# Will this change to a Trainium2 kernel pass its check?

The kernel runs 3 model parts in a row (lintf, moonenc, read2) on the 8 cores of one Trainium2 chip. It is written with Tile and Bass and kept as a source tree under src/, which a build step joins into one file. The check builds it, runs it in the instruction-level simulator with the race detector on, and compares the outputs with a reference. The source before the change passes.

## The change

~~~diff
--- a/src/common/arena.py
+++ b/src/common/arena.py
@@ -16,7 +16,7 @@
     "lintf.sums": (5, 6, 7, 5),
     "lintf.qkv": (2, 3), "lintf.heads": 5,
     "lintf.rows": 4,
-    "lintf.scores": 6, "lintf.state": 7,
+    "lintf.scores": (6, 2), "lintf.state": 7,
     "lintf.mix": (0, 1, 4),
     "lintf.project": (2, 3), "lintf.norm2": (0, 1),
     "lintf.up": (0, 1, 2, 3, 4, 5, 6, 7), "lintf.down": (0, 1, 2, 3),
--- a/src/lintf/attend.py
+++ b/src/lintf/attend.py
@@ -95,8 +95,8 @@
     scores.keep(k, t, 2)
     qkv.rows(k, t, 5)
     scores.keep(k, t, 3)
+    mix.divide(k, t, 0)
     scores.keep(k, t, 4)
-    mix.divide(k, t, 0)
     scores.keep(k, t, 5)
     mix.divide(k, t, 1)
     mix.divide(k, t, 2)
--- a/src/lintf/scores.py
+++ b/src/lintf/scores.py
@@ -1,18 +1,18 @@
 from src.common.arena import PSUM
 from src.common.core import Alu
-from src.lintf.config import HEAD
-BANK, STATE = PSUM["lintf.scores"], PSUM["lintf.state"]
+from src.lintf.config import HEAD, TILES
+BANKS, STATE = PSUM["lintf.scores"], PSUM["lintf.state"]
 PAIRS = 2
 def multiply(k, t, i):
     nc, odd = k.nc, i % 2
     nc.tensor.wait_ge(k.val_a, i + 1)
     if i == 0:
         nc.tensor.wait_ge(k.e0, 1)
-    nc.tensor.wait_ge(k.score_d, i)
+    nc.tensor.wait_ge(k.score_d, i if i < TILES - 1 else 0)
     for h in range(2):
         for n, j in enumerate(range(i - odd, i + 1)):
             at = 128 * ((1 + odd) * h + n)
-            put = nc.tensor.matmul(k.banks[BANK][:, at:at + 128], t.qkT[:, 2, 128 * j:128 * j + 128], t.qkT[:, h, 128 * i:128 * i + 128],
+            put = nc.tensor.matmul(k.banks[BANKS[i // (TILES - 1)]][:, at:at + 128], t.qkT[:, 2, 128 * j:128 * j + 128], t.qkT[:, h, 128 * i:128 * i + 128],
                                    start=True, stop=True)
     put.then_inc(k.score, 1)
     if i < 2 * PAIRS:
@@ -32,7 +32,7 @@
 def keep(k, t, i):
     width = 128 * (1 + i % 2)
     k.nc.vector.wait_ge(k.score, i + 1)
-    src = k.banks[BANK][:, :2 * width].rearrange("p (h t) -> p h t", h=2)
+    src = k.banks[BANKS[i // (TILES - 1)]][:, :2 * width].rearrange("p (h t) -> p h t", h=2)
     mask = k.const.mask[:, 256 - width:].unsqueeze(1).to_broadcast([128, 2, width])
     k.nc.vector.tensor_tensor(t.sT[:, i, :, :width], src, mask, op=Alu.mult).then_inc(k.score_d, 1)
 
--- a/src/schedule.py
+++ b/src/schedule.py
@@ -23,7 +23,7 @@
     fold.selectors(k, lt)
     own.prepare(k)
     out, up, down = lintf_plan.later_loads(lt, ins)
-    weights.run("load_lintf", [lintf_plan.own_loads(lt, ins, k.nc.sync.partition_id()), out, up, constants.late_loads(k.const, ins), moonenc_plan.angle_loads(mt, ins), moonenc_plan.qkvo_loads(mt, ins, 0)])
+    weights.run("load_lintf", [lintf_plan.own_loads(lt, ins, k.nc.sync.partition_id()), out, up, constants.late_loads(k.const, ins), moonenc_plan.angle_loads(mt, ins)])
     lintf.attend_and_share(k, lt)
     constants.turn_late(k)
     lintf.project_and_share(k, lt)
@@ -33,25 +33,26 @@
     (up0, dn0), (up1, dn1) = (moonenc_plan.mlp_loads(mt, ins, l) for l in range(2))
     weights.run("load_table0", [tables[:2]], pace=1)
     table.run(k, rt, 0)
-    weights.run("load_down", [down, tables[6:8], tables[10:11]], pace=2)
+    weights.run("load_down", [down, moonenc_plan.qkvo_loads(mt, ins, 0), tables[10:11]], pace=2)
     lintf.expand_and_share(k, lt, 8)
     lintf.finish(k, lt, 4, lintf.rest(k, lt, 0, 4, 0))
-    weights.run("load_moon0", [up0], pace=3)
+    weights.run("load_table3", [tables[6:8], tables[8:9]], pace=3)
     moonenc.enter_and_share(k, mt, 0, lt.y0[0], lintf.rest(k, lt, 0, 0, 4, mt.x))
     table.run(k, rt, 3)
-    weights.run("load_table4", [tables[8:10], dn0], pace=4)
+    weights.run("load_table4", [tables[9:10], up0], pace=4)
     moonenc.attend_and_share(k, mt, 0, 4)
     y0 = lintf.keep_rows(k, lt, 0)
     table.run(k, rt, 4)
+    weights.run("load_dn0", [dn0], pace=5)
     moonenc.finish(k, mt, 0, lintf.rest(k, lt, 4, 4, 0))
-    weights.run("load_moon1", [moonenc_plan.qkvo_loads(mt, ins, 1), tables[4:6], tables[11:], dn1], pace=5)
+    weights.run("load_moon1", [moonenc_plan.qkvo_loads(mt, ins, 1), tables[4:6], tables[11:]], pace=5)
     moonenc.enter_and_share(k, mt, 1, mt.x, lintf.rest(k, lt, 8, 4, 1))
     table.run(k, rt, 2)
     moonenc.attend_and_share(k, mt, 1, 4, lambda: lintf.share_rest(k, lt))
     weights.run("load_up1", [up1], pace=6)
     read2.clear(k, rt)
     table.run(k, rt, 5)
-    weights.run("load_table1", [read2_plan.mlp_loads(rt, ins), tables[2:3]], pace=7)
+    weights.run("load_table1", [dn1, read2_plan.mlp_loads(rt, ins), tables[2:3]], pace=7)
     moonenc.finish(k, mt, 1, read2.fold(k, rt, lintf.totals(k, lt)))
     y0 = lintf.keep_rows(k, lt, 1, y0)
     read2.enter_and_share(k, rt, mt)
~~~

## Review

Nothing has been read yet beyond the change, which moves scores to two PSUM banks, moves mix.divide earlier and reorders weight loads. Which files does src/ hold?

~~~text
$ wc -l src/*
     1 src/NAME
   206 src/build.py
    54 src/common/arena.py
    76 src/common/constants.py
    38 src/common/core.py
    54 src/common/exchange.py
    17 src/common/flips.py
    47 src/common/norms.py
    12 src/common/own.py
     6 src/common/products.py
    13 src/common/softmax.py
    20 src/common/stream.py
     5 src/common/warm.py
   118 src/lintf/attend.py
     9 src/lintf/config.py
    51 src/lintf/finish.py
    75 src/lintf/fold.py
    47 src/lintf/layer.py
    42 src/lintf/mix.py
    53 src/lintf/mlp.py
    37 src/lintf/norm1.py
    64 src/lintf/outproj.py
    65 src/lintf/plan.py
    48 src/lintf/qkv.py
    52 src/lintf/rest.py
    37 src/lintf/scores.py
    13 src/main.py
    60 src/moonenc/attend.py
    11 src/moonenc/config.py
    85 src/moonenc/enter.py
    27 src/moonenc/layer.py
    39 src/moonenc/mlp.py
    30 src/moonenc/norm.py
    23 src/moonenc/outproj.py
    57 src/moonenc/plan.py
    34 src/moonenc/prepare.py
    30 src/moonenc/scores.py
    25 src/moonenc/tail.py
    53 src/moonenc/weigh.py
    10 src/read2/config.py
    42 src/read2/enter.py
    73 src/read2/gate.py
    14 src/read2/gather.py
    34 src/read2/layer.py
    58 src/read2/merge.py
    61 src/read2/plan.py
   160 src/read2/readout.py
    19 src/read2/roots.py
    35 src/read2/table.py
    65 src/schedule.py
  2305 total
~~~

The listing shows src/lintf/attend.py with 118 lines, where mix.divide moves ahead of scores.keep. What is the engine order around those calls?

~~~text
$ cat -n src/lintf/attend.py | sed -n '40,118p'
40	    qkv.flip(k, t, 4)
41	    scores.multiply(k, t, 3)
42	    mix.weigh(k, t, 2)
43	    qkv.flip(k, t, 5)
44	    scores.multiply(k, t, 4)
45	    mix.weigh(k, t, 3)
46	    scores.multiply(k, t, 5)
47	    mix.weigh(k, t, 4)
48	    mix.flip(k, t, 0)
49	    mix.weigh(k, t, 5)
50	    mix.flip(k, t, 1)
51	    mix.flip(k, t, 2)
52	def scalar(k, t):
53	    k.nc.scalar.preload_act_table(Act.Exp)
54	    fold.keep_bias(k, t)
55	    fold.weights(k, t, 0)
56	    norm1.evacuate(k, t, 0)
57	    fold.high_parts(k, t)
58	    norm1.evacuate(k, t, 1)
59	    norm1.keep(k, t, 0)
60	    norm1.evacuate(k, t, 2)
61	    for i in range(6):
62	        qkv.low(k, t, i)
63	        if i < 5:
64	            norm1.keep(k, t, i + 1)
65	        qkv.exp(k, t, i)
66	        if i < 3:
67	            norm1.evacuate(k, t, i + 3)
68	        if i >= 2:
69	            qkv.keep(k, t, i - 2)
70	        if i == 4:
71	            scores.keep_state(k, t, 0)
72	    qkv.keep(k, t, 4)
73	    scores.keep_state(k, t, 1)
74	    qkv.keep(k, t, 5)
75	    for g in range(3):
76	        mix.keep(k, t, g)
77	def vector(k, t):
78	    fold.keep_gain(k, t)
79	    fold.weights(k, t, 1)
80	    fold.weights(k, t, 2)
81	    norm1.stats(k, t, 0)
82	    norm1.stats(k, t, 1)
83	    fold.low_parts(k, t)
84	    norm1.stats(k, t, 2)
85	    norm1.stats(k, t, 3)
86	    qkv.rows(k, t, 0)
87	    norm1.stats(k, t, 4)
88	    qkv.rows(k, t, 1)
89	    norm1.stats(k, t, 5)
90	    qkv.rows(k, t, 2)
91	    qkv.rows(k, t, 3)
92	    scores.keep(k, t, 0)
93	    qkv.rows(k, t, 4)
94	    scores.keep(k, t, 1)
95	    scores.keep(k, t, 2)
96	    qkv.rows(k, t, 5)
97	    scores.keep(k, t, 3)
98	    scores.keep(k, t, 4)
99	    mix.divide(k, t, 0)
100	    scores.keep(k, t, 5)
101	    mix.divide(k, t, 1)
102	    mix.divide(k, t, 2)
103	def pool(k, t):
104	    k.nc.gpsimd.memset(t.va[:, :, :, HEAD:], 1.0).then_inc(k.e0, 1)
105	    for i in range(6):
106	        norm1.parts(k, t, i)
107	def finish(k, t, done):
108	    c, n = k.const, k.norm
109	    counts(done, (k.stat, 6), (k.rsq, 30), (k.scaled, 6), (k.shift, 6), (k.e0, 1), (k.mm_a, 3), (k.top, 6), (k.val, 6), (k.val_a, 6), (k.score, 6), (k.e3, 4),
110	           (k.pv_a, 2), (k.score_d, 6), (k.low, 6))
111	    done[(k.flip, 9)] = [*t.x, t.mix, c.ident]
112	    done[(k.mm, 6)] = [t.xT, t.w_g, t.rows, t.pairs]
113	    done[(k.e1, 3)] = [t.g_row, t.b_row, t.b_qkv, t.b6, t.sel, c.ones, *t.w]
114	    done[(k.e2, 4)] = [t.g_cols, t.high, t.low]
115	    done[(k.exp, 6)] = [t.e, t.one]
116	    done[(k.pv, 3)] = [t.sT, t.va, t.qk, t.qkT, t.state, t.six, c.mask]
117	    done[(k.pv_d, 3)] = [n.st, n.mv, n.root, n.power, n.shift]
118	    done[(k.flip_a, 9)] = [t.mixT, *k.banks]
~~~

The lines show the vector order. Hazards: scores in bank 2 against lintf.qkv, keep(4) behind mix.divide(0), and reordered loads. What does src/lintf/qkv.py wait on?

~~~text
$ cat -n src/lintf/qkv.py | sed -n '1,48p'
1	from src.common.arena import PSUM
2	from src.common import flips
3	from src.common.core import Act, Alu
4	from src.lintf.config import HEAD, KT
5	BANKS, HEADS = PSUM["lintf.qkv"], PSUM["lintf.heads"]
6	def project(k, t, i):
7	    k.nc.tensor.wait_ge(k.flip_a, i + 1)
8	    if i >= 2:
9	        k.nc.tensor.wait_ge(k.top, i - 1)
10	    for n in range(KT):
11	        k.nc.tensor.matmul(k.banks[BANKS[i % 2]][:, :384], t.xT[:, n, 128 * i:128 * i + 128], t.w_g[:, n].rearrange("p j c -> p (j c)"),
12	                           start=n == 0, stop=False)
13	def complete(k, t, i):
14	    if i == 0:
15	        k.nc.tensor.wait_ge(k.e2, 4)
16	    k.nc.tensor.wait_ge(k.shift, i + 1)
17	    k.nc.tensor.matmul(k.banks[BANKS[i % 2]][:, :384], t.rows[:, i, :], t.pairs[:], start=False, stop=True).then_inc(k.mm, 1)
18	def low(k, t, i):
19	    k.nc.scalar.wait_ge(k.mm, i + 1)
20	    k.nc.scalar.wait_ge(k.rsq, 5 * i + 5)
21	    k.nc.scalar.activation(t.e[:, i % 3, :], k.banks[BANKS[i % 2]][:, :256], Act.Relu, bias=t.one[:], scale=k.norm.shift[:, i:i + 1]).then_inc(k.low, 1)
22	def exp(k, t, i):
23	    e = t.e[:, i % 3, :]
24	    k.nc.scalar.wait_ge(k.low, i + 1)
25	    k.nc.scalar.activation(e, e, Act.Exp, scale=-1.0).then_inc(k.exp, 1)
26	def rows(k, t, i):
27	    nc, ps, root = k.nc, k.banks[BANKS[i % 2]], k.norm.root[:, i:i + 1]
28	    nc.vector.wait_ge(k.exp, i + 1)
29	    if i >= 3:
30	        nc.vector.wait_ge(k.val, i - 2)
31	        nc.vector.wait_ge(k.e3, i - 2)
32	    e = t.e[:, i % 3, :].rearrange("p (j h e) -> p j h e", j=2, h=2)
33	    z = ps[:, :256].rearrange("p (j h e) -> p j h e", j=2, h=2)
34	    for j, dst in enumerate(heads_of(t, i)):
35	        nc.vector.scalar_tensor_tensor(dst, z[:, j], root, e[:, j], op0=Alu.mult, op1=Alu.max)
36	    src = ps[:, 256:384].rearrange("p (h e) -> p h e", h=2)
37	    nc.vector.tensor_scalar(t.va[:, i, :, :HEAD], src, root, None, op0=Alu.mult).then_inc(k.top, 1)
38	def heads_of(t, i):
39	    blocks = t.qk[:, i % 3, :]
40	    return blocks[:, :384].rearrange("p (h e) -> p h e", h=2)[:, :, :HEAD], blocks[:, 256:].rearrange("p (h e) -> p h e", h=2)
41	def flip(k, t, i):
42	    k.nc.tensor.wait_ge(k.top, i + 1)
43	    k.nc.tensor.wait_ge(k.val_a, i)
44	    flips.flip(k, HEADS, [t.qk[:, i % 3, 128 * j:128 * j + 128] for j in range(3)], 128).then_inc(k.val, 1)
45	def keep(k, t, i):
46	    k.nc.scalar.wait_ge(k.val, i + 1)
47	    src = k.half(HEADS)[:, :384].rearrange("p (j t) -> p j t", j=3)
48	    flips.copy_out(k.nc.scalar, t.qkT[:, :, 128 * i:128 * i + 128], src).then_inc(k.val_a, 1)
~~~

The vector order at lines 92 to 102 puts mix.divide(0) after keep(4) before the change. Which semaphores do the functions of src/lintf/mix.py wait on and increment?

~~~text
$ cat -n src/lintf/mix.py | sed -n '1,42p'
1	from src.common.arena import PSUM
2	from src.common import softmax
3	from src.common.products import product
4	from src.lintf.config import DIV_EPS, HEAD
5	BANKS = PSUM["lintf.mix"]
6	GROUPS = ((0, 1, 2), (3, 4), (5,))
7	FLIPS = 6
8	def weigh(k, t, i):
9	    nc, g = k.nc, next(g for g, tiles in enumerate(GROUPS) if i in tiles)
10	    nc.tensor.wait_ge(k.score_d, i + 1)
11	    if i == 0:
12	        nc.tensor.wait_ge(k.flip_a, FLIPS)
13	    if i >= 2:
14	        nc.tensor.wait_ge(k.pv_a, i // 2)
15	    for h in range(2):
16	        at = ((i - GROUPS[g][0]) * 2 + h) * 65
17	        steps = [(t.sT[:, i, h, 128 * n:128 * n + 128], t.va[:, j, h, :]) for n, j in enumerate(range(i - i % 2, i + 1))]
18	        steps += [(t.qkT[:, h, 128 * i:128 * i + 128], t.state[:, p, :]) for p in range(i // 2)]
19	        put = product(k, k.banks[BANKS[g]][:, at:at + 65], steps)
20	    if i == GROUPS[g][-1]:
21	        put.then_inc(k.pv, 1)
22	def divide(k, t, g):
23	    nc, first, count = k.nc, GROUPS[g][0], len(GROUPS[g])
24	    ps = k.banks[BANKS[g]][:, :130 * count].rearrange("p (i h e) -> p i h e", i=count, h=2)
25	    den = k.norm.st[:, g, 0, :2 * count].rearrange("p (i h) -> p i h", i=count)
26	    nc.vector.wait_ge(k.pv, g + 1)
27	    nc.vector.tensor_scalar_add(den, ps[:, :, :, HEAD], DIV_EPS)
28	    nc.vector.drain()
29	    mix = t.mix[:, first:first + count, :].rearrange("p i (h e) -> p i h e", h=2)
30	    softmax.divided(k, mix, ps[:, :, :, :HEAD], den, den, [128, count, 2, HEAD]).then_inc(k.pv_d, 1)
31	def flip(k, t, g):
32	    nc, bank = k.nc, k.half(BANKS[g])
33	    nc.tensor.wait_ge(k.pv_d, g + 1)
34	    for n, i in enumerate(GROUPS[g]):
35	        put = nc.tensor.transpose(bank[:, n * 128:n * 128 + 128], t.mix[:, i, :], k.const.ident[:])
36	    put.then_inc(k.flip, 1)
37	def keep(k, t, g):
38	    first, count = GROUPS[g][0], len(GROUPS[g])
39	    k.nc.scalar.wait_ge(k.flip, FLIPS + g + 1)
40	    src = k.half(BANKS[g])[:, :128 * count].rearrange("p (i s a) -> p i s a", i=count, s=8)
41	    dst = t.mixT[:, :, first:first + count, :].rearrange("p s i a -> p i s a")
42	    k.nc.scalar.copy(dst, src).then_inc(k.flip_a, 1)
~~~

In those lines divide(0) needs pv 1 from weigh(2), standing ahead of multiply(4). The schedule lines of the change call weights.run with pace numbers and lists of loads. How does src/common/stream.py issue, order and signal these loads?

~~~text
$ cat -n src/common/stream.py | sed -n '1,20p'
1	from src.common.core import whole
2	RING = 11
3	class Stream:
4	    def __init__(self, k):
5	        self.k, self.next = k, 0
6	        self.ring = [k.tc.alloc_semaphore(f"load{r}") for r in range(RING)]
7	    def run(self, name, groups, pace=0, queues=()):
8	        k, done, turns = self.k, {}, list(queues)
9	        assert len(groups) <= RING, name
10	        with k.tc.tile_critical(name=name, done=done):
11	            if pace:
12	                k.nc.sync.wait_ge(k.pace, pace)
13	            for group in groups:
14	                sem = self.ring[self.next % RING]
15	                self.next += 1
16	                for _, dst, src in group:
17	                    queue = (k.nc.sync, k.nc.scalar)[turns.pop(0) if turns else 0]
18	                    queue.dma_start(out=dst, in_=src).then_inc(sem, 16)
19	                done[(sem, 16 * len(group))] = [tensor for tensor, _, _ in group]
20	            whole(done)
~~~

src/common/stream.py lines 10 to 12 wait on k.pace inside a tile_critical. Which lines name k.pace, and which of those increment it?

~~~text
$ grep -rnE '\.pace\b|"pace"' src
src/common/core.py:25:        self.pace = tc.alloc_semaphore("pace")
src/common/stream.py:12:                k.nc.sync.wait_ge(k.pace, pace)
src/moonenc/outproj.py:13:            k.nc.tensor.nop().then_inc(k.pace, 1)
src/moonenc/attend.py:27:            k.nc.tensor.nop().then_inc(k.pace, 1)
src/read2/gate.py:32:    nc.tensor.nop().then_inc(k.pace, 1)
src/lintf/mlp.py:44:                    k.nc.tensor.nop().then_inc(k.pace, 1)
src/lintf/outproj.py:16:            k.nc.tensor.nop().then_inc(k.pace, 1)
src/lintf/finish.py:38:        k.nc.tensor.nop().then_inc(k.pace, 1)
~~~

moonenc.finish and its MLP use dn0 and dn1, whose loads the change moves later. Which waits and done entries does src/moonenc/tail.py hold?

~~~text
$ cat -n src/moonenc/tail.py | sed -n '1,25p'
1	from src.common import norms
2	from src.common.core import counts, touch, whole
3	from src.moonenc import mlp, outproj
4	from src.moonenc.plan import weight
5	def run(k, t, l, beside):
6	    done, c, b = {}, k.const, k.banks
7	    with k.tc.tile_critical(name=f"moon_tail{l}", done=done):
8	        touch(k.nc.vector, t.x, t.h, t.hT)
9	        touch(k.nc.scalar, t.hT, t.gT)
10	        touch(k.nc.gpsimd, k.norm.root)
11	        outproj.run(k, t, l)
12	        mlp.run(k, t, l, beside)
13	        norms.finish(k, done, 1, t.h)
14	        counts(done, (k.flip_a, 1))
15	        done[(k.mm, 2)] = [weight(t, "w_o", l), t.mixA]
16	        done[(k.flip, 2)] = [c.ident]
17	        done[(k.flip_d, 1)] = [b[5], c.late_f]
18	        done[(k.mm, 5)] = [weight(t, "w_up", l)]
19	        done[(k.mm_a, 2)] = [b[2]]
20	        done[(k.mm_a, 3)] = [t.hT, b[7]]
21	        done[(k.mm, 7)] = [weight(t, "w_dn", l), weight(t, "b_dn", l), t.gT, c.ones]
22	        done[(k.mm_d, 4 - 2 * l)] = [t.x, k.norm.st]
23	        done[(k.mm_d, 4) if l == 0 else (k.mm, 7)] += [b[4], b[6]]
24	        beside.end(done)
25	        whole(done)
~~~

The pace grep listed six increments, one in src/moonenc/outproj.py line 13. Open: dn0 and dn1 wait for a pace value. On which lines does outproj.py increment pace?

~~~text
$ cat -n src/moonenc/outproj.py | sed -n '1,23p'
1	from src.common import norms
2	from src.common.arena import PSUM
3	from src.common.core import Alu
4	from src.common.products import product
5	from src.moonenc.config import HALVES, HEADS, OWN
6	from src.moonenc.plan import weight
7	BANKS = PSUM["moon.project"]
8	def run(k, t, l):
9	    w = weight(t, "w_o", l)
10	    for h, cols in enumerate(HALVES):
11	        product(k, out(k, BANKS, h), [(t.mixA[:, head, :], w[:, head, cols]) for head in range(HEADS)]).then_inc(k.mm, 1)
12	        if h == 0:
13	            k.nc.tensor.nop().then_inc(k.pace, 1)
14	    for h in range(2):
15	        k.nc.vector.wait_ge(k.mm, h + 1)
16	        add(k, t, BANKS, h)
17	def out(k, banks, h):
18	    return k.banks[banks[h]][:OWN, :HALVES[h].stop - HALVES[h].start]
19	def add(k, t, banks, h):
20	    x = t.x[:, HALVES[h]]
21	    k.nc.vector.tensor_tensor(x, out(k, banks, h), x, op=Alu.add)
22	    k.nc.vector.drain()
23	    norms.piece(k, 0, h, x, OWN).then_inc(k.mm_d, 1)
~~~

Where in src/moonenc/mlp.py does the tensor engine first read w_dn and b_dn?

~~~text
$ cat -n src/moonenc/mlp.py | sed -n '1,39p'
1	from src.common.arena import PSUM
2	from src.common.core import Act
3	from src.common.products import product, row_of_ones
4	from src.moonenc import norm, outproj
5	from src.moonenc.config import GROUPS, HALVES, KP, KT, OWN
6	from src.moonenc.plan import weight
7	BANKS = PSUM["moon.down"]
8	def up(k, t, l, g):
9	    w, (first, last) = weight(t, "w_up", l), GROUPS[g]
10	    for m in range(first, last):
11	        rows = [KP] * (KT - 1) + [KP + 1]
12	        steps = [(w[:rows[kk], kk, 128 * m:128 * m + 128], t.hT[:rows[kk], kk, :]) for kk in range(KT)]
13	        put = product(k, k.banks[PSUM["moon.up"][g]][:, OWN * (m - first):OWN * (m - first + 1)], steps)
14	    put.then_inc(k.mm, 1)
15	def gelu(k, t, g):
16	    first, last = GROUPS[g]
17	    k.nc.scalar.wait_ge(k.mm, 3 + g)
18	    k.nc.scalar.activation(t.gT[:, first:last, :].rearrange("p m t -> p (m t)"), k.banks[PSUM["moon.up"][g]][:, :OWN * (last - first)],
19	                           Act.Gelu_apprx_tanh).then_inc(k.mm_a, 1)
20	def run(k, t, l, beside):
21	    nc = k.nc
22	    norm.run(k, t, t.x[:], "moonenc_g_m", l, 0, 0, 0, 0, beside)
23	    norm.ready(k, 0, 0)
24	    nc.scalar.preload_act_table(Act.Gelu_apprx_tanh)
25	    for g in range(3):
26	        up(k, t, l, g)
27	        gelu(k, t, g)
28	    nc.scalar.preload_act_table(Act.Exp if l == 0 else Act.Silu)
29	    w = weight(t, "w_dn", l)
30	    for h, cols in enumerate(HALVES):
31	        out = outproj.out(k, BANKS, h)
32	        product(k, out, [row_of_ones(k, OWN, weight(t, "b_dn", l)[:, cols])], last=False)
33	        for g, (first, last) in enumerate(GROUPS):
34	            nc.tensor.wait_ge(k.mm_a, g + 1)
35	            put = product(k, out, [(t.gT[:, m, :], w[:, m, cols]) for m in range(first, last)], first=False, last=g == 2)
36	        put.then_inc(k.mm, 1)
37	        if l == 0:
38	            nc.vector.wait_ge(k.mm, 6 + h)
39	            outproj.add(k, t, BANKS, h)
~~~

The schedule lines move qkvo_loads of layer 0 from load_lintf to load_down. Which lines of src/moonenc read the w_q, w_k, w_v and w_o tiles, and does prepare.py name them?

~~~text
$ grep -rnE 'weight\(|w_[qkvo]|w_\{|getattr|hd_|arena\.place' src/moonenc
src/moonenc/tail.py:15:        done[(k.mm, 2)] = [weight(t, "w_o", l), t.mixA]
src/moonenc/tail.py:18:        done[(k.mm, 5)] = [weight(t, "w_up", l)]
src/moonenc/tail.py:21:        done[(k.mm, 7)] = [weight(t, "w_dn", l), weight(t, "b_dn", l), t.gT, c.ones]
src/moonenc/mlp.py:3:from src.common.products import product, row_of_ones
src/moonenc/mlp.py:9:    w, (first, last) = weight(t, "w_up", l), GROUPS[g]
src/moonenc/mlp.py:29:    w = weight(t, "w_dn", l)
src/moonenc/mlp.py:32:        product(k, out, [row_of_ones(k, OWN, weight(t, "b_dn", l)[:, cols])], last=False)
src/moonenc/plan.py:4:    rows = [(f"w_{n}{l}", "moon", 3328 * j, (KP, 4, 416), BF) for j, n in enumerate("qkv") for l in range(2)]
src/moonenc/plan.py:5:    rows += [(f"w_o{l}", "moon", 9984, (52, 8, 416), BF) for l in range(2)]
src/moonenc/plan.py:13:    return k.arena.place_all("moon", rows + [
src/moonenc/plan.py:25:        ("hd_k", "mail", 832, (96, 8, 52), BF),
src/moonenc/plan.py:26:        ("hd_q", "mail", 1664, (96, 8, 52), BF),
src/moonenc/plan.py:37:def weight(t, name, l):
src/moonenc/plan.py:38:    return getattr(t, f"{name}{l}")
src/moonenc/plan.py:42:        w = weight(t, f"w_{n}", l)
src/moonenc/plan.py:43:        out.append((w, w[:], ins[f"moonenc_w_{n}"][l].rearrange("(p k) n -> p k n", p=KP)))
src/moonenc/plan.py:44:    w = weight(t, "w_o", l)
src/moonenc/plan.py:45:    return out + [(w, w[:], ins["moonenc_w_o"][l].rearrange("(h e) n -> e h n", h=8))]
src/moonenc/plan.py:47:    up, dn, bd = (weight(t, n, l) for n in ("w_up", "w_dn", "b_dn"))
src/moonenc/enter.py:10:    w = weight(t, ("w_k", "w_q")[n], l)
src/moonenc/enter.py:14:    w = weight(t, "w_v", l)
src/moonenc/enter.py:26:    hd, shape = (t.hd_k, t.hd_q)[n], [OWN, HEADS, TURN]
src/moonenc/enter.py:41:    k.nc.scalar.copy((t.hd_k, t.hd_q)[n][:, :, TURN:], z[:, :, TURN:]).then_inc(k.exp, 1)
src/moonenc/enter.py:43:    hd = (t.hd_k, t.hd_q)[n]
src/moonenc/enter.py:55:        touch(k.nc.scalar, t.hT, t.hd_k, t.out)
src/moonenc/enter.py:75:        done[(k.mm, 2)] = [weight(t, "w_k", l), weight(t, "w_q", l)]
src/moonenc/enter.py:76:        done[(k.val, 2)] = [weight(t, "w_v", l)]
src/moonenc/enter.py:78:        done[(k.flip, 4)] = [t.hd_k, t.hd_q, t.hT, c.late_f, c.ident, b[2]]
src/moonenc/outproj.py:9:    w = weight(t, "w_o", l)
~~~

The pace grep listed src/moonenc/attend.py line 27, while load_table4 with pace 4 stands before attend. Under which condition and at what place does attend.py increment pace?

~~~text
$ cat -n src/moonenc/attend.py | sed -n '8,60p'
8	        touch(k.nc.vector, t.qB, t.nm, t.mix, t.inv)
9	        touch(k.nc.scalar, t.V, t.pT, t.mixT)
10	        touch(k.nc.gpsimd, t.kB, t.vB)
11	        scores.order_queries(k, t)
12	        scores.order(k, t)
13	        warm.inline(k, 4, idle)
14	        tensor(k, t, l)
15	        vector(k, t)
16	        scalar(k, t, l)
17	        finish(k, t, done)
18	        whole(done)
19	def tensor(k, t, l):
20	    order = ("s0 s1 x t0 s2 v t1 s3 w0 t2 s4 w1 w2 t3 s5 w3 m0 t4 w4 w5 m1 t5 w6 m2 w7 w8 m3 f0 m4 m5 f1 f2").split()
21	    steps = {"s": scores.multiply, "t": scores.flip, "w": weigh.multiply, "m": weigh.values, "f": weigh.flip}
22	    for step in order:
23	        if step == "v":
24	            weigh.flip_values(k, t)
25	        elif step == "x":
26	            warm.inline(k, weigh.UNITS[1], 4)
27	            k.nc.tensor.nop().then_inc(k.pace, 1)
28	        else:
29	            steps[step[0]](k, t, int(step[1:]))
30	def vector(k, t):
31	    for i in range(TILES):
32	        scores.maximum(k, t, i)
33	    scores.keep(k, t, TILES - 1)
34	    for g in range(3):
35	        weigh.divide(k, t, g)
36	def scalar(k, t, l):
37	    if l == 0:
38	        k.nc.scalar.preload_act_table(Act.Exp)
39	    steps = {"r": scores.keep, "e": weigh.exp}
40	    for step in "r0 v r1 e0 r2 e1 e2 r3 e3 r4 e4 e5 e6 e7 e8".split():
41	        if step == "v":
42	            weigh.keep_values(k, t)
43	        else:
44	            steps[step[0]](k, t, int(step[1:]))
45	    for g in range(3):
46	        weigh.keep(k, t, g)
47	def finish(k, t, done):
48	    b = k.banks
49	    counts(done, (k.e0, 2), (k.e1, 2), (k.e2, 1), (k.flip_d, TILES - 1))
50	    done[(k.score, TILES)] = [t.got]
51	    done[(k.score_d, TILES)] = [b[2]]
52	    done[(k.low, TILES)] = [t.nm]
53	    done[(k.mm, weigh.COUNT)] = [t.kB, t.qB, t.vB]
54	    done[(k.exp, weigh.COUNT)] = [b[bank] for bank in weigh.UNITS]
55	    done[(k.pv, 3)] = [t.pT, t.V]
56	    done[(k.pv_d, 3)] = [t.inv]
57	    done[(k.flip, 4)] = [t.mix, k.const.ident]
58	    done[(k.flip_a, 2)] = [b[weigh.BANKS[0]]]
59	    done[(k.flip_a, 3)] = [b[weigh.BANKS[1]]]
60	    done[(k.flip_a, 4)] = [t.mixT, b[weigh.BANKS[2]]]
~~~

The pace grep listed src/lintf/mlp.py line 44, while load_down with pace 2 stands before the stage that reads its down tile. Where does that increment stand against the first w_dn read?

~~~text
$ cat -n src/lintf/mlp.py | sed -n '6,53p'
6	def up(k, t, n, turn):
7	    c, m = n // 4, n % 4
8	    out = k.banks[PSUM["lintf.up"][n]][:, :384].rearrange("p (r t) -> p r t", r=4)
9	    for kk in range(4):
10	        put = k.nc.tensor.matmul(out, t.w_up[:, 4 * turn + kk, m * 128:m * 128 + 128], t.h2A[turn][:, 4 * c:4 * c + 4, kk, :],
11	                                 start=turn + kk == 0, stop=turn == 1 and kk == 3)
12	    if turn == 1:
13	        put.then_inc(k.mm, 1)
14	def gelu(k, t, n):
15	    c, m = n // 4, n % 4
16	    k.nc.scalar.wait_ge(k.mm, n + 1)
17	    src = k.banks[PSUM["lintf.up"][n]][:, :384].rearrange("p (r i a) -> p r i a", r=4, i=TILES)
18	    dst = t.hidT[:, m, :, 64 * c:64 * c + 64].rearrange("p i (r a) -> p r i a", r=4)
19	    k.nc.scalar.activation(dst, src, Act.Gelu_apprx_tanh, bias=t.b_up[:, m:m + 1]).then_inc(k.mm_a, 1)
20	def down(k, t, i):
21	    k.nc.tensor.wait_ge(k.mm_a, 8)
22	    if i >= 4:
23	        k.nc.tensor.wait_ge((k.pv_a, k.pv_d)[i % 2], i // 2 - 1)
24	    steps = [(t.hidT[:, kk, i, :], t.w_dn[:, kk, :FIRST]) for kk in range(4)]
25	    product(k, k.banks[PSUM["lintf.down"][i % 4]][:, :FIRST], steps).then_inc(k.pv, 1)
26	def keep(k, t, i):
27	    engine, event = ((k.nc.scalar, k.pv_a), (k.nc.vector, k.pv_d))[i % 2]
28	    engine.wait_ge(k.pv, i + 1)
29	    copy = engine.tensor_copy if i % 2 else engine.copy
30	    copy(t.yp[i][:], k.banks[PSUM["lintf.down"][i % 4]][:, :FIRST]).then_inc(event, 1)
31	def run(k, t, idle):
32	    done, b = {}, k.banks
33	    with k.tc.tile_critical(name="lintf_mlp", done=done):
34	        touch(k.nc.scalar, t.hidT, *t.yp)
35	        touch(k.nc.vector, *t.yp)
36	        k.nc.scalar.preload_act_table(Act.Gelu_apprx_tanh)
37	        warm.inline(k, PSUM["lintf.up"][7], idle)
38	        for turn in range(2):
39	            for n in range(8):
40	                up(k, t, n, turn)
41	                if turn == 1:
42	                    gelu(k, t, n)
43	                elif n == 3:
44	                    k.nc.tensor.nop().then_inc(k.pace, 1)
45	        for i in range(TILES):
46	            down(k, t, i)
47	            keep(k, t, i)
48	        counts(done, (k.mm, 8), (k.mm_a, 8), (k.pv, 6))
49	        for i in range(TILES):
50	            done[((k.pv_a, k.pv_d)[i % 2], i // 2 + 1)] = [t.yp[i]]
51	        done[(k.pv_a, 3)] += [b[0], b[2]]
52	        done[(k.pv_d, 3)] += [*t.h2A, t.w_up, t.b_up, t.hidT, t.w_dn, k.const.ident, *b]
53	        whole(done)
~~~

The lines place the pace increments at lintf/outproj 16, lintf/mlp 44, lintf/finish 38, moonenc/attend 27, read2/gate 32 and moonenc/outproj 13, the last ahead of the w_dn reads at moonenc/mlp 32 to 35. softmax.divided and the read2 bodies stay unread. Does the changed kernel pass the check?

## Verdict

1. Tile 5 of the scores moves to PSUM bank 2 and loses its score_d wait. Bank 2 held qkv tile 4, read by low(4) and rows(4). multiply(5) waits val_a 6: scalar keep(5) follows low(4) and waits val 6; flip(5) waits top 6; vector rows(5) follows rows(4). Closed. Bank 2 is released at flip_a 9, behind keep(5).
2. divide(0) now precedes scores.keep(4). It needs pv 1 from weigh(2), which stands before multiply(4) and waits score_d 3, given by keep(2). No cycle.
3. load_dn0 (pace 5) and dn1 (pace 7) are traced before the tails that increment pace. moonenc/outproj line 13 increments after the first w_o product; w_dn and b_dn are read later, at mlp lines 32 to 35, so PE likely reaches the increment first. This weighs most; load_down with lintf/mlp line 44 has the same form.
4. up0 waits pace 4 from attend line 27 and is read in the tail. qkvo 0 waits pace 2; its w_q, w_k and w_v are read in enter, its w_o in outproj.py, in the tail; the grep shows no weight read in prepare.py.
5. Still open: softmax.divided was not read; likely harmless.

Forecast: passes.

## The check

~~~text
tile_stack_lintf_moonenc_read2.py: 48 modules, 2149 lines
Relative error of output 0 in the simulator: 2.978e-03
Relative error of output 1 in the simulator: 3.476e-03
Relative error of output 2 in the simulator: 9.876e-03
1 passed
~~~

## What the pass rests on

The run passed, with relative errors 2.978e-03, 3.476e-03 and 9.876e-03, which agrees with the answer. The read lines show multiply(5) with no score_d wait left, so the separate bank of tile 5 is what keeps it from the scores that keep(4) reads. Does the kernel fail when tile 5 goes back to bank 6 and all else stays?

The second bank in lintf.scores keeps multiply(5) away from bank 6, where keep(4) still reads the scores of tile 4. multiply(5) waits val_a 6, whose chain reaches rows(5) on the vector engine, and weigh(3) ahead of it waits score_d 4, given by keep(3). Neither covers keep(4), which now also stands behind divide(0). With bank 6 for both, the matmul writes of tile 5 and the vector read of tile 4 have no order, and the race detector should report them.

~~~diff
--- a/src/common/arena.py
+++ b/src/common/arena.py
@@ -16,7 +16,7 @@
     "lintf.sums": (5, 6, 7, 5),
     "lintf.qkv": (2, 3), "lintf.heads": 5,
     "lintf.rows": 4,
-    "lintf.scores": (6, 2), "lintf.state": 7,
+    "lintf.scores": (6, 6), "lintf.state": 7,
     "lintf.mix": (0, 1, 4),
     "lintf.project": (2, 3), "lintf.norm2": (0, 1),
     "lintf.up": (0, 1, 2, 3, 4, 5, 6, 7), "lintf.down": (0, 1, 2, 3),
~~~

Data race: the build should pass, and the race detector should raise RaceCondition on PSUM bank 6, between a tensor matmul from multiply(5) in src/lintf/scores.py and the vector tensor_tensor of keep(4).

~~~text
tile_stack_lintf_moonenc_read2.py: 48 modules, 2149 lines
E   concourse.bass_interp.WorkerRaceCondition: Worker process crashed during simulation: 1 (exit code 1), 2 (exit code 1), 3 (exit code 1), 4 (exit code 1), 5 (exit code 1), 6 (exit code 1), 7 (exit code 1), 8 (exit code 1)
E   Worker 1 raised bass_rust.PsumBankConflict: PSUM bank conflict (core 0): DVE READ(bank6) and the earlier PE WRITE(bank6) both use PSUM bank 6, partitions 0-31, and nothing orders them: the earlier instruction is PE instruction #222 and engine DVE is only synchronized with PE instructions through #212. Two engines may not access one 2048-byte PSUM bank within the same 32-partition quadrant at the same time, reads included and whether or not their bytes overlap (here partitions 0-127 on PE and 0-127 on DVE): the bank is one single-ported RAM per partition and the hardware does not arbitrate. On trn2 the NEFF runs to completion and NRT reports TRAINIUM_NC_ERROR_TYPE_PSUM_COLLISION (NRT_EXEC_COMPLETED_WITH_ERR, code 1004), a colliding read can return corrupted data and a colliding Activation or DVE write is mostly dropped; measured for every pairing of a PE write, an Activation read or write and a DVE read or write in one block, clean across quadrants and across banks. Order the two with a semaphore wait, or put them on different banks. (neuron-cc's scheduler fences such pairs, in a 
E   Prior Instruction I-654 :  PE Matmult out=[dt.float32@bank6_set+384:[[512, 128], [1, 128]]] in=[dt.bfloat16@timed_kernel/lintf_qkT_157_set+1408:[[2304, 128], [1, 128]], dt.bfloat16@timed_kernel/lintf_qkT_157_set+2176:[[2304, 128], [1, 128]]] start_tensor_calc=True stop_tensor_calc=True tile_size=(128, 128) tile_position=(0, 0)  update:S[score]++1 layer=timed_kernel
E   Current Instruction I-860 : DVE TensorTensor wait:S[score]>=5 out=[dt.bfloat16@timed_kernel/lintf_sT_156_set+2048:[[3072, 128], [256, 2], [1, 128]]] in=[dt.float32@bank6_set:[[512, 128], [1, 256]], dt.bfloat16@timed_kernel/const_mask_95_set+128:[[256, 128], [0, 2], [1, 128]]] op=AluOpType.mult  update:S[score_d]++1 layer=timed_kernel
E   Prior WRITE AP: PhysicalAccessPattern(ap=[[512, 128], [1, 128]], offset=384, dtype=dt.float32, dynamic_ap_info=None, memref='bank6', memsetref='bank6_set', shape_register=None, bass_ap=None)
E   Current READ AP: PhysicalAccessPattern(ap=[[512, 128], [1, 256]], offset=0, dtype=dt.float32, dynamic_ap_info=None, memref='bank6', memsetref='bank6_set', shape_register=None, bass_ap=None)
E   Prior Instruction Traceback:
E     File "test_sim_stack_lintf_moonenc_read2.py", line 1161, in test_tile_stack_lintf_moonenc_read2
E       _rtest()
E     File "test_sim_stack_lintf_moonenc_read2.py", line 867, in test_tile_stack_lintf_moonenc_read2
E       _ret = tile_stack_lintf_moonenc_read2_kernel(tc, ins, outs)
E     File "src/main.py:13, in tile_stack_lintf_moonenc_read2_kernel
E       schedule__run(tc, ins, outs)
E     File "src/schedule.py:15, in schedule__run
E       schedule__program(k, lt, mt, rt, ins, outs)
E     File "src/schedule.py:27, in schedule__program
E       lintf_layer__attend_and_share(k, lt)
E     File "src/lintf/layer.py:8, in lintf_layer__attend_and_share
E       lintf_attend__run(k, t)
E     File "src/lintf/attend.py:9, in lintf_attend__run
E       lintf_attend__tensor(k, t)
E     File "src/lintf/attend.py:46, in lintf_attend__tensor
E       lintf_scores__multiply(k, t, 5)
E     File "src/lintf/scores.py:15, in lintf_scores__multiply
E       put = nc.tensor.matmul(k.banks[lintf_scores__BANKS[i // (lintf_config__TILES - 1)]][:, at:at + 128], t.qkT[:, 2, 128 * j:128 * j + 128], t.qkT[:, h, 128 * i:128 * i + 128],
E   Current Instruction Traceback:
E     File "test_sim_stack_lintf_moonenc_read2.py", line 1161, in test_tile_stack_lintf_moonenc_read2
E       _rtest()
E     File "test_sim_stack_lintf_moonenc_read2.py", line 867, in test_tile_stack_lintf_moonenc_read2
E       _ret = tile_stack_lintf_moonenc_read2_kernel(tc, ins, outs)
E     File "src/main.py:13, in tile_stack_lintf_moonenc_read2_kernel
E       schedule__run(tc, ins, outs)
E     File "src/schedule.py:15, in schedule__run
E       schedule__program(k, lt, mt, rt, ins, outs)
E     File "src/schedule.py:27, in schedule__program
E       lintf_layer__attend_and_share(k, lt)
E     File "src/lintf/layer.py:8, in lintf_layer__attend_and_share
E       lintf_attend__run(k, t)
E     File "src/lintf/attend.py:11, in lintf_attend__run
E       lintf_attend__vector(k, t)
...
E       lintf_scores__keep(k, t, 4)
E     File "src/lintf/scores.py:37, in lintf_scores__keep
E       k.nc.vector.tensor_tensor(t.sT[:, i, :, :width], src, mask, op=common_core__Alu.mult).then_inc(k.score_d, 1)
E   (The other workers' errors are in this exception's `raised`, and on stderr.)
1 failed
~~~

## Why

In src/lintf/scores.py the change lowers the score_d wait of multiply(5) from 5 to 0, and src/common/arena.py moves tile 5 to PSUM bank 2 while tile 4 stays in bank 6. That version passed. With both tiles in bank 6 and all else kept, the run failed with WorkerRaceCondition, worker 1 raising PsumBankConflict: nothing ordered a matmul of multiply(5) and the vector read of keep(4). For bank 2, val_a 6 leads back through qkv.keep(5), behind low(4), and through qkv.flip(5) to qkv.rows(5), behind rows(4); the runs do not isolate that chain, the earlier divide(0) or the moved loads.

In these versions, multiply(5) and keep(4) held with the score_d 5 wait on one bank or with separate banks, and failed with neither.

Read before the verdict: src/lintf/attend.py:40-118, src/lintf/qkv.py:1-48, src/lintf/mix.py:1-42, src/common/stream.py:1-20, src/moonenc/tail.py:1-25, src/moonenc/outproj.py:1-23, src/moonenc/mlp.py:1-39, src/moonenc/attend.py:8-60, src/lintf/mlp.py:6-53.
